# Will this change to a Trainium2 kernel pass its check?

The kernel runs 3 model parts in a row (unet, mamba780, pythia1b) on the 8 cores of one Trainium2 chip. It is written with Tile and Bass and kept as a source tree under src/, which a build step joins into one file. The check builds it, runs it in the instruction-level simulator with the race detector on, and compares the outputs with a reference. The source before the change passes.

## The change

~~~diff
--- a/src/mamba/conv.py
+++ b/src/mamba/conv.py
@@ -27,13 +27,12 @@
     pe, s = k.pe, k.sb
     pe.wait_ge(k.sem("mc.dv"), 2)
     for j in range(4):
-        for q in range(3):
-            at = LEFT - 3 + j + 128 * q
-            mm = pe.matmul(bank[32 * q : 32 * q + 32, 0:128], s["dpg"][:, j], s["uS"][:, 0, at : at + 128], start=(j == 0), stop=(j == 3), tile_position=(0, 32 * q))
+        at = LEFT - 3 + j
+        mm = pe.matmul(bank[0:32, 0:384], s["dpg"][:, j], s["uS"][:, 0, at : at + 384], start=(j == 0), stop=(j == 3), tile_position=(0, 0))
     mm.then_inc(k.sem("mc.pe"), 1)
 def share_send(k, bank):
     s, a, v, ac, dv = k.sb, k.act, k.dve, k.sem("mc.ac"), k.sem("mc.dv")
-    x, e, m = bank[0:96, 0:128], s["pga"][:], s["pgm"][:]
+    x, e, m = bank[0:32, 0:384], s["pga"][:], s["pgm"][:]
     a.wait_ge(k.sem("mc.pe"), 1)
     a.activation(e, x, ACT.Abs).then_inc(ac, 1)
     a.wait_ge(ac, 1)
@@ -48,5 +47,5 @@
     v.tensor_tensor(s["pgs"][:], x, m, ALU.mult).then_inc(dv, 1)
     k.pool.wait_ge(dv, 4)
     for b, name in enumerate(("putT", "getT")):
-        to_all(k, s[name][:], s["pgs"][b : 6 * SHARE : 2, :], "R (j c) t -> S (R c) (j t)", k.sem("mq.in"), k.sem("mg.l"), j=3)
+        to_all(k, s[name][:], s["pgs"][b : 2 * SHARE : 2, :], "R c t -> S (R c) t", k.sem("mq.in"), k.sem("mg.l"))
 
--- a/src/mamba/plan.py
+++ b/src/mamba/plan.py
@@ -19,17 +19,19 @@
 PLAN += pack("UA", 19456, [("wcol", (P, 10), BF), ("pick", (P, 112), BF)])
 PLAN += pack("UA", 2560, [("xrow", (LAST, CH), BF), ("xres", (P, 12, LAST), BF)])
 PLAN += pack("MA", 0, [("sq", (P, CHUNKS, 384), BF)])
+PLAN += pack("MA", 0, [("pga", (32, 384), F32), ("pgm", (32, 384), F32), ("pgs", (32, 384), BF)])
 PLAN += pack("MA", 0, [("sz", (P, 3, MINE), BF), ("mg", (P, 3, MINE), BF), ("gT", (P, 3, 384), BF), ("sqj", (P, MINE), BF)])
 PLAN += pack("MA", 7680, [("Rb", (P, 384), F32), ("uS", (P, 4, 392), BF), ("valT", (P, 3, 384), BF), ("putT", (P, 384), BF), ("getT", (P, 384), BF)])
 PLAN += pack("MA", 16992, [
-    ("dg", (P, 12, 128), BF), ("dpg", (P, 4, 32), BF), ("pga", (96, 128), F32), ("pgm", (96, 128), F32), ("pgs", (96, 128), BF), ("dskip", (P, 3, 128), BF),
+    ("dg", (P, 12, 128), BF), ("dpg", (P, 4, 32), BF), ("dskip", (P, 3, 128), BF),
     ("mvrow", (17, 128), BF), ("trow", (4, 512), BF), ("tpg", (4, 2 * SHARE), BF), ("brow3", (1, 18), BF), ("gcol", (P, 17), F32), ("tapc", (P, 16), F32), ("b18", (P, 18), F32), ("skc", (P, 3), F32), ("rst", (P, 3), F32),
     ("dx", (P, 18), F32), ("dl", (P, 18), F32), ("dt", (P, 18), F32), ("da", (P, 18), F32), ("na", (P, 6), F32), ("nrl", (P, 18), F32),
     ("tot", (P, 18), F32), ("er", (P, 18), F32), ("de", (P, 18), F32), ("et", (P, 18), F32), ("ssq", (P, 3), F32),
     ("rs", (96, 3), F32), ("rs24", (24, 1), F32), ("pickx", (P, 112), F32),
     ("f2", (P, 12), F32), ("f3", (P, 6), F32)])
 PLAN += pack("UG", 12288, [("pb2", (P, CH), BF)])
-PLAN += pack("MA", 16992, [("rxs", (96, 3, 512), BF), ("vald3", (P, MINE), BF)])
+PLAN += pack("MA", 16992, [("rxs", (96, 3, 512), BF)])
+PLAN += pack("MW", 23552, [("vald3", (P, MINE), BF)])
 FIRST = UNET_LOADS
 L_U, L_UX, L_KP, L_Z, L_ZX, L_O = range(FIRST, FIRST + 6)
 LOADS = FIRST + 6
~~~

## Review

The change merges three 128-column matmuls into one of 384 columns, and moves pga, pgm, pgs to MA offset 0 and vald3 to MW offset 23552. What does plan.py place in these regions?

~~~text
$ cat -n src/mamba/plan.py | sed -n '1,80p'
1	from concourse import bass
2	from src.common.arena import pack
3	from src.common.kernel import BF, F32, P
4	from src.mamba.config import CH, CHUNKS, EXTRA, HEADS, INNER, LAST, MINE, ROWS, SHARE, STATE
5	from src.unet.plan import LOADS as UNET_LOADS
6	KC = CHUNKS + EXTRA
7	PLAN = pack("CONST", 4096, [("tri", (P, 128), F32), ("ones_f", (P, 128), F32), ("mask4", (P, 512), BF), ("mask_f", (P, 512), F32)])
8	PLAN += pack("MW", 0, [("wu", (P, KC, MINE), BF), ("wz", (P, KC, MINE), BF), ("wpg", (P, KC, 2 * SHARE), BF), ("wpi", (P, CHUNKS, 2 * SHARE), BF), ("wdt", (P, KC, HEADS), BF)])
9	PLAN += pack("CONST", 1632, [("tri_bf", (P, 128), BF), ("dah", (P, 18), BF), ("dal", (P, 18), BF), ("gT24", (P, 3, 32), BF)])
10	PLAN += pack("MO", 0, [("wor", (P, 3, CH), BF)])
11	PLAN += pack("UG", 0, [("rx", (ROWS, 3, CH), BF), ("r24", (96, 2, CH), BF), ("link", (P, 384), BF), ("put2", (P, 2, 128), BF), ("pb", (P, 2, CH), BF),
12	                       ("ssg24", (LAST, 8), F32), ("ssr", (96, 8, 3), F32)])
13	PLAN += pack("UG", 9216, [("yb", (P, 3, 512), BF)])
14	PLAN += pack("UG", 15360, [("p24", (96, 512), BF)])
15	PLAN += pack("MA", 7680, [("rb", (P, 3, CH), BF)])
16	PLAN += pack("UA", 6400, [
17	    ("E", (P, 18, 128), BF), ("vald", (P, 3, MINE), BF), ("vald2", (P, 2, MINE), BF), ("S1", (P, MINE), BF), ("S2", (P, MINE), BF),
18	    ("ysum", (P, 2, MINE), F32)])
19	PLAN += pack("UA", 19456, [("wcol", (P, 10), BF), ("pick", (P, 112), BF)])
20	PLAN += pack("UA", 2560, [("xrow", (LAST, CH), BF), ("xres", (P, 12, LAST), BF)])
21	PLAN += pack("MA", 0, [("sq", (P, CHUNKS, 384), BF)])
22	PLAN += pack("MA", 0, [("sz", (P, 3, MINE), BF), ("mg", (P, 3, MINE), BF), ("gT", (P, 3, 384), BF), ("sqj", (P, MINE), BF)])
23	PLAN += pack("MA", 7680, [("Rb", (P, 384), F32), ("uS", (P, 4, 392), BF), ("valT", (P, 3, 384), BF), ("putT", (P, 384), BF), ("getT", (P, 384), BF)])
24	PLAN += pack("MA", 16992, [
25	    ("dg", (P, 12, 128), BF), ("dpg", (P, 4, 32), BF), ("pga", (96, 128), F32), ("pgm", (96, 128), F32), ("pgs", (96, 128), BF), ("dskip", (P, 3, 128), BF),
26	    ("mvrow", (17, 128), BF), ("trow", (4, 512), BF), ("tpg", (4, 2 * SHARE), BF), ("brow3", (1, 18), BF), ("gcol", (P, 17), F32), ("tapc", (P, 16), F32), ("b18", (P, 18), F32), ("skc", (P, 3), F32), ("rst", (P, 3), F32),
27	    ("dx", (P, 18), F32), ("dl", (P, 18), F32), ("dt", (P, 18), F32), ("da", (P, 18), F32), ("na", (P, 6), F32), ("nrl", (P, 18), F32),
28	    ("tot", (P, 18), F32), ("er", (P, 18), F32), ("de", (P, 18), F32), ("et", (P, 18), F32), ("ssq", (P, 3), F32),
29	    ("rs", (96, 3), F32), ("rs24", (24, 1), F32), ("pickx", (P, 112), F32),
30	    ("f2", (P, 12), F32), ("f3", (P, 6), F32)])
31	PLAN += pack("UG", 12288, [("pb2", (P, CH), BF)])
32	PLAN += pack("MA", 16992, [("rxs", (96, 3, 512), BF), ("vald3", (P, MINE), BF)])
33	FIRST = UNET_LOADS
34	L_U, L_UX, L_KP, L_Z, L_ZX, L_O = range(FIRST, FIRST + 6)
35	LOADS = FIRST + 6
36	def _rows(dst, src):
37	    by = src.rearrange("(r q) n -> r q n", q=160)
38	    return [(dst[:, 0:8], src.rearrange("(r q) n -> q r n", q=160)[0:128])] + [(dst[:, 8 + h], by[:, 128 + h : 160 : 2]) for h in range(2)]
39	def _extra(dst, src):
40	    last = src[1408:1440].rearrange("(c h) n -> c h n", h=2)
41	    return [(dst[:, 10], src[1280:1408]), (dst[0:96, 11], src[1440:1536]), (dst[0:16, 12:14], last)]
42	def loads(k):
43	    mine = k.ins["mamba780_w_u"][:, bass.ds(k.rank(k.sp) * MINE, MINE)]
44	    return [[_rows(dst, src[0:1280]), _extra(dst, src)] for dst, src in ((k.sb["wu"], mine), (k.sb["wz"], k.ins["mamba780_w_z"]))]
45	def shared(k, eng, x):
46	    return [x[:, bass.ds(k.rank(eng) * SHARE + at, SHARE)] for at in (INNER, INNER + STATE)]
47	def shared_loads(k):
48	    out = []
49	    for b, src in enumerate(shared(k, k.pool, k.ins["mamba780_w_u"])):
50	        dst = k.sb["wpg"][:, :, SHARE * b : SHARE * b + SHARE]
51	        out += _rows(dst, src[0:1280]) + _extra(dst, src)
52	    return out
53	def dt_loads(k):
54	    dst, src = k.sb["wdt"], k.ins["mamba780_w_dt"]
55	    return _rows(dst, src[0:1280]) + _extra(dst, src)
56	def output_loads(k):
57	    by = k.ins["mamba780_w_o"].rearrange("(m p) n -> p m n", p=128)
58	    return [[(k.sb["wor"][:, m], by[:, m]) for m in range(3)]]
59	def vectors(k):
60	    s, ins = k.sb, {x: k.ins[f"mamba780_{x}"] for x in ("g_a", "taps", "dt_bias", "a_log", "skip", "g_o")}
61	    g, r = ins["g_a"], s["mvrow"]
62	    by = g[0:1280].rearrange("(r q) -> r q", q=160)
63	    out = [(r[0:8, :], by[:, 0:128], False)]
64	    out += [(r[8 + h : 9 + h, :].rearrange("o (r c) -> o r c", r=8), by[:, 128 + h : 160 : 2].unsqueeze(0), True) for h in range(2)]
65	    out += [(r[10:11, :], g[1280:1408].unsqueeze(0), False), (r[11:12, 0:96], g[1440:1536].unsqueeze(0), False)]
66	    out += [(r[12 + h : 13 + h, 0:16], g[1408 + h : 1440 : 2].unsqueeze(0), True) for h in range(2)]
67	    out += [(r[14:17, :], ins["g_o"].rearrange("(m p) -> m p", p=128), False)]
68	    mine = ins["taps"][:, bass.ds(k.rank(k.act) * MINE, MINE)]
69	    out += [(s["trow"][:, 0:384], mine, False)] + [(s["tpg"][:, SHARE * b : SHARE * b + SHARE], x, False) for b, x in enumerate(shared(k, k.act, ins["taps"]))]
70	    return out + [(s["brow3"][:, 6 * i : 6 * i + 6], ins[x].unsqueeze(0), False) for i, x in enumerate(("dt_bias", "a_log", "skip"))]
~~~

The diff touches share_send and the function above it in src/mamba/conv.py. Which engines and semaphores does the whole file use around them, and what do the lines say of uS, dpg, putT and getT?

~~~text
$ cat -n src/mamba/conv.py | sed -n '1,60p'
1	from src.common.exchange import to_all
2	from src.common.kernel import ACT, ALU
3	from src.mamba.config import SHARE
4	LEFT = 8
5	BANK = (1, 3, 4, 5)
6	READY = (4, 5, 6, 7)
7	def pad(k):
8	    k.dve.memset(k.sb["gT24"][:], 0.0)
9	    k.dve.memset(k.sb["uS"][:, :, 0:LEFT], 0.0).then_inc(k.sem("mc.dv"), 1)
10	def scale(k, x):
11	    v = k.dve
12	    v.wait_ge(k.sem("mn.dv"), 2)
13	    v.wait_ge(k.sem("mj.pe"), READY[x])
14	    v.tensor_tensor(k.sb["uS"][:, x, LEFT : LEFT + 384], k.ps[BANK[x]][:, 0:384], k.sb["Rb"][:], ALU.mult).then_inc(k.sem("mc.dv"), 1)
15	def taps(k, x):
16	    pe, s = k.pe, k.sb
17	    pe.wait_ge(k.sem("mc.dv"), 4 + x)
18	    for j in range(4):
19	        at = LEFT - 3 + j
20	        mm = pe.matmul(k.ps[BANK[x]][:, 0:384], s["dg"][:, 4 * (x - 1) + j], s["uS"][:, x, at : at + 384], start=(j == 0), stop=(j == 3))
21	    mm.then_inc(k.sem("mc.pe"), 1)
22	def activate(k, x):
23	    a, s = k.act, k.sb
24	    a.wait_ge(k.sem("mc.pe"), 1 + x)
25	    a.activation(s["valT"][:, x - 1], k.ps[BANK[x]][:, 0:384], ACT.Silu).then_inc(k.sem("mc.ac"), 1)
26	def share(k, bank):
27	    pe, s = k.pe, k.sb
28	    pe.wait_ge(k.sem("mc.dv"), 2)
29	    for j in range(4):
30	        for q in range(3):
31	            at = LEFT - 3 + j + 128 * q
32	            mm = pe.matmul(bank[32 * q : 32 * q + 32, 0:128], s["dpg"][:, j], s["uS"][:, 0, at : at + 128], start=(j == 0), stop=(j == 3), tile_position=(0, 32 * q))
33	    mm.then_inc(k.sem("mc.pe"), 1)
34	def share_send(k, bank):
35	    s, a, v, ac, dv = k.sb, k.act, k.dve, k.sem("mc.ac"), k.sem("mc.dv")
36	    x, e, m = bank[0:96, 0:128], s["pga"][:], s["pgm"][:]
37	    a.wait_ge(k.sem("mc.pe"), 1)
38	    a.activation(e, x, ACT.Abs).then_inc(ac, 1)
39	    a.wait_ge(ac, 1)
40	    a.activation(e, e, ACT.Exp, scale=-1.0).then_inc(ac, 1)
41	    a.wait_ge(ac, 2)
42	    a.activation(e, e, ACT.Ln, bias=1.0).then_inc(ac, 1)
43	    v.wait_ge(ac, 3)
44	    v.scalar_tensor_tensor(m, x, 0.0, e, ALU.min, ALU.subtract).then_inc(dv, 1)
45	    a.wait_ge(dv, 3)
46	    a.activation(m, m, ACT.Exp).then_inc(ac, 1)
47	    v.wait_ge(ac, 4)
48	    v.tensor_tensor(s["pgs"][:], x, m, ALU.mult).then_inc(dv, 1)
49	    k.pool.wait_ge(dv, 4)
50	    for b, name in enumerate(("putT", "getT")):
51	        to_all(k, s[name][:], s["pgs"][b : 6 * SHARE : 2, :], "R (j c) t -> S (R c) (j t)", k.sem("mq.in"), k.sem("mg.l"), j=3)
~~~

Lines 26 to 51 show share waiting on mc.dv and share_send using ACT, DVE and pool; plan.py places sz also at MA 0. Open hazards: pga, pgm, pgs against the tiles of sz's row; shifted tiles after dpg against rxs; the row layout sent by to_all. The two files named the tiles but not their other users. Where in src/ are pga, pgm, pgs, vald3, dpg, dskip and rxs used, and where are share and share_send called?

~~~text
$ grep -rnE 'pga|pgm|pgs|vald3|dpg|dskip|rxs|share_send|\bshare\(' src
src/mamba/rows.py:22:    k.act.copy(s["rxs"][:, i], bank[0:96, :]).then_inc(k.sem("mr.rx"), 1)
src/mamba/rows.py:67:    v.scalar_tensor_tensor(s["yb"][0:96, i], bank[0:96, :], s["rs"][:, i : i + 1], s["rxs"][:, i], ALU.mult, ALU.add).then_inc(k.sem("mr.y"), 1)
src/mamba/plan.py:25:    ("dg", (P, 12, 128), BF), ("dpg", (P, 4, 32), BF), ("pga", (96, 128), F32), ("pgm", (96, 128), F32), ("pgs", (96, 128), BF), ("dskip", (P, 3, 128), BF),
src/mamba/plan.py:32:PLAN += pack("MA", 16992, [("rxs", (96, 3, 512), BF), ("vald3", (P, MINE), BF)])
src/mamba/conv.py:26:def share(k, bank):
src/mamba/conv.py:32:            mm = pe.matmul(bank[32 * q : 32 * q + 32, 0:128], s["dpg"][:, j], s["uS"][:, 0, at : at + 128], start=(j == 0), stop=(j == 3), tile_position=(0, 32 * q))
src/mamba/conv.py:34:def share_send(k, bank):
src/mamba/conv.py:36:    x, e, m = bank[0:96, 0:128], s["pga"][:], s["pgm"][:]
src/mamba/conv.py:48:    v.tensor_tensor(s["pgs"][:], x, m, ALU.mult).then_inc(dv, 1)
src/mamba/conv.py:51:        to_all(k, s[name][:], s["pgs"][b : 6 * SHARE : 2, :], "R (j c) t -> S (R c) (j t)", k.sem("mq.in"), k.sem("mg.l"), j=3)
src/mamba/ssd.py:46:    v.tensor_tensor(heads(s["vald3"][:]), turned(k, 0), over(s["f3"], 0, HEAD), ALU.mult).then_inc(dv, 1)
src/mamba/ssd.py:59:    terms = ((0, s["vald3"][:]), (1, s["vald2"][:, 1])) if n == 2 else ((0, s["vald2"][:, 0]),)
src/mamba/ssd.py:70:        pe.matmul(bank[:, 128 * m : 128 * m + 128], s["valT"][:, m, 128 * c : 128 * c + 128], s["dskip"][:, m], start=(m == 0), stop=False, skip_group_check=True)
src/mamba/prep.py:56:        out, ones = (s["dg"][:, i], s["eye_bf"][:]) if i < 12 else (s["dpg"][:, i - 12], s["pick"][:, 80:112])
src/mamba/prep.py:59:        mm = v.tensor_scalar(s["dskip"][:, m], s["eye_bf"][:], s["skc"][:, m : m + 1], None, ALU.mult)
src/pythia/norm.py:39:        v.tensor_tensor(t[:, a:b], x[:, 0 : b - a], s["pgain"][:, 2 * i, a:b], ALU.mult).then_inc(done, 1)
src/pythia/norm.py:41:        v.tensor_tensor(h[:, a:b], t[:, a:b], s["pgain"][:, 2 * i + 1, a:b], ALU.add).then_inc(done, 1)
src/pythia/plan.py:13:    ("xT", (P, CHUNKS, TOK), BF), ("ha", (P, CHUNKS, TOK), BF), ("hm", (P, CHUNKS, TOK), BF), ("pgain", (P, 4, CHUNKS, TOK), BF), ("pt1", (P, CHUNKS, TOK), BF),
src/pythia/prep.py:46:        k.dve.tensor_copy(k.sb["pgain"][:, i], src).then_inc(k.sem("pg.dv"), 1)
src/schedule.py:82:    m_conv.share(k, b[2])
src/schedule.py:83:    m_conv.share_send(k, b[2])
~~~

The lines so far name CHUNKS, MINE, SHARE and EXTRA without values. What are their values in src/mamba/config.py?

~~~text
$ grep -rnE . src/mamba/config.py
1:POS, BLOCKS, CH, INNER, STATE = 384, 3, 1536, 3072, 128
2:HEADS, HEAD = 6, 64
3:MINE = HEADS * HEAD
4:LAST = 24
5:ROWS = 16
6:CHUNKS = 10
7:EXTRA = 4
8:FOLD = ((0, 10, 128), (1, 11, 96), (8, 12, 16), (9, 13, 16))
9:SHARE = STATE // 8
10:EPS = 1e-5
11:MASK = -(2.0**100)
12:EIGHT = ("core_a", "core_b", "hbm")
13:SHARD = {f"mamba780_{x}": (None, EIGHT) for x in ("w_z", "w_dt")}
14:SHARD |= {"mamba780_w_o": (EIGHT, None)}
15:SHARD |= {f"mamba780_{x}": (EIGHT,) for x in ("dt_bias", "a_log", "skip", "g_o")}
~~~

Schedule lines 82 and 83 pass b[2] to share and share_send: what stands after them in src/schedule.py?

~~~text
$ cat -n src/schedule.py | sed -n '81,160p'
81	    decay.cumulate(k, b[0])
82	    m_conv.share(k, b[2])
83	    m_conv.share_send(k, b[2])
84	    decay.fades(k, 0, b[7], "mn.dv", 1)
85	    decay.fades(k, 1, b[0], "md.dv", 8)
86	    decay.fades(k, 2, b[6], "mn.dv", 2)
87	    for x in (1, 2):
88	        m_conv.scale(k, x)
89	    decay.fades(k, 3, b[7], "mf.ac", 4)
90	    decay.fades(k, 4, b[0], "mf.ac", 8)
91	    decay.factors(k)
92	    load_table(k, SILU)
93	    k.pe.wait_ge(k.sem("un.y"), 4)
94	    proj.channels(k, b[5], 256)
95	    m_conv.scale(k, 3)
96	    rows.residual(k)
97	    output.send_rows(k, y0)
98	    stream.issue_by(k.pool, k.sem("w.qkv"), pythia.attention(k, "kv"))
99	    rows.repeat(k)
100	    for x in (1, 2, 3):
101	        m_conv.taps(k, x)
102	        m_conv.activate(k, x)
103	    k.pe.wait_ge(k.sem("mf.ac"), 16)
104	    ssd.link(k, b[7])
105	    ssd.turn(k)
106	    ssd.values(k)
107	    proj.gate(k, b[6], 2, "mf.ac", 12)
108	    gate.silu(k, 2, b[6])
109	    ssd.late_values(k, 1)
110	    ssd.state(k, 2, b[0])
111	    ssd.state_copy(k, 2, b[0])
112	    ssd.inside(k, 2, b[1])
113	    ssd.late_values(k, 0)
114	    ssd.carried_pe(k, 2, b[2])
115	    ssd.carried_dve(k, 2, b[2])
116	    ssd.state(k, 1, b[3])
117	    ssd.inside(k, 1, b[5])
118	    ssd.inside(k, 0, b[4])
119	    gate.gate(k, 2, b[1])
120	    ssd.state_copy(k, 1, b[3])
121	    rows.spread(k, 0, b[2], (k.sem("ms.dv"), 11))
122	    gate.turn(k, 2, b[6])
123	    m_output.partial24(k, b[7])
124	    ssd.carried_pe(k, 1, b[0])
125	    k.pe.wait_ge(k.sem("mg.dv"), 1)
126	    k.pe.wait_ge(k.sem("mr.rx"), 1)
127	    m_output.residual_rows(k, b[1], b[2])
128	    proj.gate(k, b[3], 1, "ms.dv", 12)
129	    gate.silu(k, 1, b[3])
130	    ssd.carried_dve(k, 1, b[0])
131	    gate.gate(k, 1, b[5])
132	    m_output.residual_turn(k, b[2])
133	    proj.gate(k, b[6], 0, "mg.t", 2)
134	    gate.silu(k, 0, b[6])
135	    gate.turn(k, 1, b[3])
136	    gate.gate(k, 0, b[4])
137	    rows.spread(k, 1, b[7], (k.sem("mo.p24"), 1))
138	    rows.spread(k, 2, b[1], (k.sem("mo.x"), 3))
139	    rows.partial_pe(k, 0, b[0], (k.sem("ms.dv"), 13))
140	    rows.copy(k, 0, b[0])
141	    gate.turn(k, 0, b[6])
142	    load_table(k, SQRT)
143	    rows.squares_send(k)
144	    rows.partial_pe(k, 1, b[7], (k.sem("mr.rx"), 2))
145	    rows.copy(k, 1, b[7])
146	    p_prep.gains(k)
147	def pythia_layer(k, y1):
148	    b = k.ps
149	    k.sp.wait_ge(k.sem("mj.pe"), 10)
150	    k.sp.wait_ge(k.sem("mg.r24"), 64)
151	    stream.issue(k, pythia.L_PO, pythia.out(k) + pythia.down(k, 0) + pythia.down(k, 1))
152	    k.pe.wait_ge(k.sem("mg.t"), 4)
153	    m_output.sum24(k, b[6])
154	    rows.partial_pe(k, 2, b[2], (k.sem("mo.x"), 4))
155	    rows.copy(k, 2, b[2])
156	    rows.partial_pe(k, 3, b[5], (k.sem("mg.dv"), 2))
157	    rows.copy(k, 3, b[5])
158	    rows.partial_send(k, 0)
159	    p_norm.mean(k, b[6][:, 312:336])
160	    rows.partial_pe(k, 4, b[1], (k.sem("mr.rx"), 3))
~~~

The schedule calls gate.gate after share_send, which sends pgs by to_all. pgs would span MA 3072 to 3840, which is mg index 1. What does to_all in src/common/exchange.py do with the pattern and j, and does mg.l tell that pgs was read?

~~~text
$ cat -n src/common/exchange.py | sed -n '1,80p'
1	from concourse.replica_groups import get_cc_xor_peer_info
2	from src.common.kernel import CORES
3	PIECES = 64
4	def to_all(k, dst, src, pattern, arrived, local, **sizes):
5	    return k.pool.remote_dma_broadcast_einops(dst, src, remote_sem=arrived, local_sem=local, repeat=pattern, sizes=sizes or None)
6	def deal(k, dst, src, pattern, arrived, local):
7	    return k.pool.remote_dma_broadcast_einops(dst, src, remote_sem=arrived, local_sem=local, rearrange=pattern)
8	def arrival(k, n, piece):
9	    return k.sem(f"ag{n % 2}{piece}")
10	def sent(k, n):
11	    return k.sem(f"agl{n % 2}"), PIECES * (n // 2 + 1)
12	def gather160(k, n, buf, wide, fold, cut, sem, value):
13	    width = wide.shape[1]
14	    js = width // 128
15	    local = k.sem(f"agl{n % 2}")
16	    def straight(piece, a, b):
17	        to_all(k, buf[:, 0:8, a:b], wide[:, a:b], "R p t -> S p R t", arrival(k, n, piece), local)
18	    k.pool.wait_ge(sem, value - 1)
19	    straight("A", 0, cut)
20	    k.pool.wait_ge(sem, value)
21	    for h in range(2):
22	        to_all(k, buf[:, 8 + h, 0:width], fold[h : 32 * js : 2, :], "R (j c) t -> S (R c) (j t)", arrival(k, n, "F"), local, j=js)
23	    straight("B", cut, width)
24	def engines(rank):
25	    mask = get_cc_xor_peer_info(rank, rank).peer_dma_mask
26	    return [e for e in range(16) if mask >> e & 1]
27	GAIN = sum(len(engines(r)) for r in range(1, CORES))
28	def to_rank0(k, moves, sem):
29	    for arm in k.pool.switch_core_id(n=128):
30	        r = arm.logical % CORES
31	        if r == 0:
32	            k.pool.nop()
33	            continue
34	        peer = get_cc_xor_peer_info(arm.logical, r)
35	        assert peer.peer_dma_mask == sum(1 << e for e in engines(r))
36	        todo = moves(r)
37	        for i, (dst, src) in enumerate(todo):
38	            mask = sum(1 << e for e in engines(r)[i :: len(todo)])
39	            k.pool.remote_dma(dst, src, k.sem(sem), k.sem("p2p"), peer.peer_pid, peer.peer_routing_id, mask)
40	def on_rank0_wait(k, sem, value, ready):
41	    for arm in k.pool.switch_core_id(n=128):
42	        if arm.logical % CORES == 0:
43	            k.pool.wait_ge(k.sem(sem), value)
44	        else:
45	            k.pool.nop()
46	    k.pool.nop().then_inc(k.sem(ready), 1)
47	def sends_done(k, calls):
48	    for arm in k.pool.switch_core_id(n=128):
49	        r = arm.logical % CORES
50	        if r:
51	            k.pool.wait_ge(k.sem("p2p"), calls * len(engines(r)))
52	        else:
53	            k.pool.nop()
~~~

The schedule showed gate.silu, gate.gate and gate.turn after share_send. Which engine writes sz, mg, sqj and gT in src/mamba/gate.py, and after which waits?

~~~text
$ cat -n src/mamba/gate.py | sed -n '1,60p'
1	from src.common.kernel import ACT, ALU, BF
2	from src.common.turn import columns, turn as turn_blocks
3	from src.mamba.config import MINE
4	from src.mamba.ssd import CARRIED_DV, INSIDE
5	def silu(k, c, bank):
6	    k.act.wait_ge(k.sem("mj.pe"), 10 - c)
7	    k.act.activation(k.sb["sz"][:, c], bank[:, 0:MINE], ACT.Silu, scale=k.sb["rst"][:, c : c + 1]).then_inc(k.sem("mg.ac"), 1)
8	def gate(k, c, bank):
9	    s, v, a = k.sb, k.dve, k.act
10	    v.wait_ge(k.sem("ms.pe"), INSIDE[c])
11	    v.wait_ge(k.sem("mg.ac"), 3 - c)
12	    y = bank[:, 0:MINE]
13	    if c:
14	        v.wait_ge(k.sem("ms.dv"), CARRIED_DV[c])
15	        v.tensor_tensor(s["ysum"][:, c - 1], y, s["ysum"][:, c - 1], ALU.add).then_inc(k.sem("mg.dv"), 1)
16	        v.wait_ge(k.sem("mg.dv"), 3 - c)
17	        y = s["ysum"][:, c - 1]
18	    v.tensor_tensor(s["mg"][:, c], y, s["sz"][:, c], ALU.mult).then_inc(k.sem("mg.out"), 1)
19	    a.wait_ge(k.sem("mg.out"), 3 - c)
20	    if c < 2:
21	        a.wait_ge(k.sem("mg.sq"), 2 - c)
22	    a.activation(s["sqj"][:], s["mg"][:, c], ACT.Square, accum_out=s["ssq"][:, c : c + 1]).then_inc(k.sem("mg.sq"), 1)
23	def turn(k, c, bank):
24	    s, pe, v, n = k.sb, k.pe, k.dve, 3 - c
25	    b = bank[:].bitcast(BF)
26	    pe.wait_ge(k.sem("mg.out"), n)
27	    turn_blocks(k, zip(columns(b, 3), columns(s["mg"][:, c], 3))).then_inc(k.sem("mg.pe"), 1)
28	    v.wait_ge(k.sem("mg.pe"), n)
29	    src = b[:, 0:384].rearrange("p (m t) -> p m t", m=3)
30	    gain = s["gcol"][:, 14:17].unsqueeze(2)
31	    if c == 2:
32	        v.tensor_tensor(s["gT24"][:, :, 0:24], src[:, :, 104:128], gain.to_broadcast([128, 3, 24]), ALU.mult).then_inc(k.sem("mg.t"), 1)
33	    v.tensor_tensor(s["gT"][:, :, 128 * c : 128 * c + 128], src, gain.to_broadcast([128, 3, 128]), ALU.mult).then_inc(k.sem("mg.t"), 1)
~~~

The grep showed vald3 written at ssd.py line 46 and read at line 59. Which waits stand around that write and read, and who waits for putT and getT?

~~~text
$ cat -n src/mamba/ssd.py | sed -n '1,80p'
1	from src.common.kernel import ALU, BF
2	from src.mamba.config import HEAD, HEADS, MINE
3	INSIDE, CARRIED_PE, CARRIED_DV = {2: 5, 1: 8, 0: 9}, {2: 6, 1: 10}, {2: 11, 1: 13}
4	FIRST_DV = {2: 6, 1: 8, 0: 10}
5	STATE_DV, STATE_PE, COPIED_DV = {2: 5, 1: 7}, {2: 4, 1: 7}, {2: 9, 1: 12}
6	def heads(ap):
7	    return ap.rearrange("p (h e) -> p h e", h=HEADS)
8	def over(col, c, n):
9	    return col[:, HEADS * c : HEADS * c + HEADS].unsqueeze(2).to_broadcast([128, HEADS, n])
10	def link(k, bank):
11	    s, pe, a, v = k.sb, k.pe, k.act, k.dve
12	    pe.wait_ge(k.sem("mq.in"), 32)
13	    for c in range(3):
14	        t = slice(128 * c, 128 * c + 128)
15	        mm = pe.matmul(bank[:, t], s["putT"][:, t], s["getT"][:, t])
16	    mm.then_inc(k.sem("ms.pe"), 1)
17	    a.wait_ge(k.sem("ms.pe"), 1)
18	    a.copy(s["link"][:], bank[:, 0:384]).then_inc(k.sem("ms.ac"), 1)
19	    v.wait_ge(k.sem("ms.ac"), 1)
20	    v.wait_ge(k.sem("mf.ac"), 18)
21	    for c in (2, 1, 0):
22	        e = s["E"][:, 6 * c : 6 * c + 6]
23	        v.tensor_tensor(e, e, s["link"][:, 128 * c : 128 * c + 128].unsqueeze(1).to_broadcast([128, HEADS, 128]), ALU.mult).then_inc(k.sem("ms.dv"), 1)
24	def turn(k):
25	    s, pe, sp = k.sb, k.pe, k.sem("ms.pe")
26	    b4, b5, eye = k.ps[4][:].bitcast(BF), k.ps[5][:].bitcast(BF), s["eye_bf"]
27	    pe.wait_ge(k.sem("mc.ac"), 7)
28	    pe.wait_ge(k.sem("mq.in"), 32)
29	    for c in range(3):
30	        for m in range(3):
31	            dst = (b4[:, 512 * c : 512 * c + 384] if c < 2 else b5[:, 0:384])[:, 128 * m : 128 * m + 128]
32	            mm = pe.transpose(dst, s["valT"][:, m, 128 * c : 128 * c + 128], eye[:])
33	        if c == 1:
34	            mm.then_inc(sp, 1)
35	    for c in range(2):
36	        mm = pe.transpose(b5[:, 512 + 128 * c : 640 + 128 * c], s["putT"][:, 128 * c : 128 * c + 128], eye[:])
37	    mm.then_inc(sp, 1)
38	def turned(k, c):
39	    b4, b5 = k.ps[4][:].bitcast(BF), k.ps[5][:].bitcast(BF)
40	    return heads(b4[:, 512 * c : 512 * c + 384] if c < 2 else b5[:, 0:384])
41	def values(k):
42	    s, v, a, sp, dv = k.sb, k.dve, k.act, k.sem("ms.pe"), k.sem("ms.dv")
43	    a.wait_ge(sp, 3)
44	    a.copy(s["put2"][:].rearrange("p c n -> p (c n)"), k.ps[5][:].bitcast(BF)[:, 512:768]).then_inc(k.sem("ms.ac"), 1)
45	    v.wait_ge(sp, 2)
46	    v.tensor_tensor(heads(s["vald3"][:]), turned(k, 0), over(s["f3"], 0, HEAD), ALU.mult).then_inc(dv, 1)
47	    v.tensor_tensor(heads(s["vald2"][:, 1]), turned(k, 1), over(s["f2"], 1, HEAD), ALU.mult).then_inc(dv, 1)
48	    v.wait_ge(k.sem("ms.ac"), 2)
49	    v.tensor_tensor(heads(s["vald"][:, 2]), turned(k, 2), over(s["dt"], 2, HEAD), ALU.mult).then_inc(dv, 1)
50	def late_values(k, c):
51	    s, v, dv = k.sb, k.dve, k.sem("ms.dv")
52	    if c == 1:
53	        v.tensor_tensor(heads(s["vald2"][:, 0]), turned(k, 0), over(s["f2"], 0, HEAD), ALU.mult).then_inc(dv, 1)
54	    v.tensor_tensor(heads(s["vald"][:, c]), turned(k, c), over(s["dt"], c, HEAD), ALU.mult).then_inc(dv, 1)
55	def state(k, n, bank):
56	    s, pe = k.sb, k.pe
57	    pe.wait_ge(k.sem("ms.dv"), STATE_DV[n])
58	    pe.wait_ge(k.sem("ms.ac"), 2)
59	    terms = ((0, s["vald3"][:]), (1, s["vald2"][:, 1])) if n == 2 else ((0, s["vald2"][:, 0]),)
60	    for c, val in terms:
61	        mm = pe.matmul(bank[:, 0:MINE], s["put2"][:, c], val, start=(c == 0), stop=(c == n - 1))
62	    mm.then_inc(k.sem("ms.pe"), 1)
63	def state_copy(k, n, bank):
64	    k.dve.wait_ge(k.sem("ms.pe"), STATE_PE[n])
65	    k.dve.tensor_copy(k.sb[f"S{n}"][:], bank[:, 0:MINE]).then_inc(k.sem("ms.dv"), 1)
66	def inside(k, c, bank):
67	    s, pe = k.sb, k.pe
68	    pe.wait_ge(k.sem("ms.dv"), FIRST_DV[c])
69	    for m in range(3):
70	        pe.matmul(bank[:, 128 * m : 128 * m + 128], s["valT"][:, m, 128 * c : 128 * c + 128], s["dskip"][:, m], start=(m == 0), stop=False, skip_group_check=True)
71	    for h in range(HEADS):
72	        mm = pe.matmul(bank[:, HEAD * h : HEAD * h + HEAD], s["E"][:, 6 * c + h], s["vald"][:, c, HEAD * h : HEAD * h + HEAD],
73	                       start=False, stop=(h == HEADS - 1), skip_group_check=True)
74	    mm.then_inc(k.sem("ms.pe"), 1)
75	def carried_pe(k, c, bank):
76	    k.pe.wait_ge(k.sem("ms.dv"), COPIED_DV[c])
77	    k.pe.matmul(bank[:, 0:MINE], k.sb["getT"][:, 128 * c : 128 * c + 128], k.sb[f"S{c}"][:]).then_inc(k.sem("ms.pe"), 1)
78	def carried_dve(k, c, bank):
79	    k.dve.wait_ge(k.sem("ms.pe"), CARRIED_PE[c])
80	    k.dve.tensor_tensor(heads(k.sb["ysum"][:, c - 1]), heads(bank[:, 0:MINE]), over(k.sb["er"], c, HEAD), ALU.mult).then_inc(k.sem("ms.dv"), 1)
~~~

Where in src/ are sections opened, semaphores mg.l and mq.in waited on, and putT and getT used?

~~~text
$ grep -rnE 'section\(|mg\.l"|mq\.in|"kp"|"putT"|"getT"|"warm"|"sq"|pk\.ac' src
src/mamba/norm.py:7:    y, sq = k.sb["yT"], k.sb["sq"]
src/mamba/norm.py:21:            mm = pe.matmul(bank[:, i : i + 1], s["sq"][:, ch, 128 * i : 128 * i + 128], s["wcol"][:, ch : ch + 1], start=(ch == 0), stop=(ch == 9))
src/mamba/output.py:38:    here, sent = k.sem("mg.r24"), k.sem("mg.l")
src/mamba/rows.py:10:    deal(k, s["rx"][:, :, 0:1280], s["xt"][:, 0:3], "R (S a) i c -> S a i (R c)", k.sem("mr.x"), k.sem("mg.l"))
src/mamba/rows.py:28:        deal(k, k.sb["ssr"][32 * n : 32 * n + ROWS], k.sb["ssq"][:], "R (S a) i -> S a R i", k.sem("mr.s"), k.sem("mg.l"))
src/mamba/plan.py:21:PLAN += pack("MA", 0, [("sq", (P, CHUNKS, 384), BF)])
src/mamba/plan.py:23:PLAN += pack("MA", 7680, [("Rb", (P, 384), F32), ("uS", (P, 4, 392), BF), ("valT", (P, 3, 384), BF), ("putT", (P, 384), BF), ("getT", (P, 384), BF)])
src/mamba/conv.py:50:    for b, name in enumerate(("putT", "getT")):
src/mamba/conv.py:51:        to_all(k, s[name][:], s["pgs"][b : 6 * SHARE : 2, :], "R (j c) t -> S (R c) (j t)", k.sem("mq.in"), k.sem("mg.l"), j=3)
src/mamba/ssd.py:12:    pe.wait_ge(k.sem("mq.in"), 32)
src/mamba/ssd.py:15:        mm = pe.matmul(bank[:, t], s["putT"][:, t], s["getT"][:, t])
src/mamba/ssd.py:28:    pe.wait_ge(k.sem("mq.in"), 32)
src/mamba/ssd.py:36:        mm = pe.transpose(b5[:, 512 + 128 * c : 640 + 128 * c], s["putT"][:, 128 * c : 128 * c + 128], eye[:])
src/mamba/ssd.py:77:    k.pe.matmul(bank[:, 0:MINE], k.sb["getT"][:, 128 * c : 128 * c + 128], k.sb[f"S{c}"][:]).then_inc(k.sem("ms.pe"), 1)
src/pythia/output.py:34:    deal(k, s["rv"][:], s["po"][:].rearrange("p c t -> p (c t)"), "R p (S f) -> S p R f", k.sem("po.r"), k.sem("mg.l"))
src/pythia/output.py:49:    to_all(k, s["y2row"][:], s["y2s"][:], "R p c -> S p (R c)", k.sem("po.y"), k.sem("mg.l"))
src/pythia/plan.py:7:PLAN += pack("MA", 0, [("kp", (P, TOK, HEAD), BF)])
src/pythia/plan.py:27:    return [_thirds(k.sb["kp"], past, (0, 8, 16, 24))]
src/pythia/attention.py:10:    pe.wait_ge(k.sem("pk.ac"), 6)
src/pythia/prep.py:31:    s, pe, a, kp, ka = k.sb, k.pe, k.act, k.sem("pk.pe"), k.sem("pk.ac")
src/pythia/prep.py:38:            mm = pe.transpose(bank[:, 128 * i : 128 * i + 128], s["kp"][:, b0 + i, 128 * m : 128 * m + 128], s["eye_bf"][:])
src/schedule.py:68:    k.pe.wait_ge(k.sem("pk.ac"), 6)
src/schedule.py:209:    k.pool.wait_ge(k.sem("mg.l"), 16 * 12)
src/schedule.py:222:    with arena.section(k, "unet"):
src/schedule.py:224:    with arena.section(k, "mamba", [("y0.ok", [y0]), *((f"y1.{j}", [y1[j]]) for j in range(3))]):
src/common/warm.py:3:        k.pe.matmul(bank[:], k.sb["eye_bf"][:], k.sb["warm"][:])
src/common/arena.py:27:def section(k, name, ready=(), engines=("pe", "act", "dve", "pool", "sp")):
src/unet/plan.py:51:    ("warm", (P, 512), BF, "MA", 26496),
src/unet/load.py:47:    v.memset(s["warm"][:], 0.0)
~~~

to_all increments mg.l locally, and the lines of src/ seen wait for mg.l at schedule line 209. mg index 1 is written by DVE at gate.py line 18, exactly on pgs bytes 3072 to 3840. Does output.py line 38 wait for mg.l or for another core before that?

~~~text
$ cat -n src/mamba/output.py | sed -n '1,80p'
1	from src.common.exchange import to_all
2	from src.common.kernel import ALU, AXIS, BF
3	from src.common.roots import by_act
4	from src.common.stream import loaded
5	from src.common.turn import columns, turn
6	from src.mamba.config import EPS, INNER, LAST
7	from src.mamba.plan import L_O
8	def residual_rows(k, bank_a, bank_b):
9	    s, a = k.sb, k.act
10	    wide, fold, x = bank_a[:].bitcast(BF), bank_b[:].bitcast(BF), s["xrow"]
11	    rows = columns(wide[0:LAST], 8) + columns(fold[0:LAST], 2)
12	    turn(k, [(dst, s["yT"][:, ch, 384 - LAST : 384]) for ch, dst in enumerate(rows)]).then_inc(k.sem("mo.xp"), 1)
13	    by = x[:, 0:1280].rearrange("p (r q) -> p r q", q=160)
14	    a.wait_ge(k.sem("mo.xp"), 1)
15	    a.copy(by[:, :, 0:128], wide[0:LAST, 0:1024].rearrange("p (r q) -> p r q", q=128))
16	    for h in range(2):
17	        a.copy(by[:, :, 128 + h : 160 : 2], fold[0:LAST, 128 * h : 128 * h + 128].rearrange("p (r c) -> p r c", r=8)).then_inc(k.sem("mo.x"), 1)
18	    a.wait_ge(k.sem("mo.x"), 2)
19	    a.copy(x[:, 1280:1536], x[:, 0:256]).then_inc(k.sem("mo.x"), 1)
20	def residual_turn(k, bank):
21	    s, pe, a, x = k.sb, k.pe, k.act, k.sb["xrow"]
22	    turned = bank[:].bitcast(BF)[:, 0 : 12 * LAST]
23	    pe.wait_ge(k.sem("mo.x"), 3)
24	    turn(k, zip(columns(turned, 12, LAST), columns(x[:], 12))).then_inc(k.sem("mo.xp"), 1)
25	    a.wait_ge(k.sem("mo.xp"), 2)
26	    a.copy(s["xres"][:].rearrange("p c t -> p (c t)"), turned).then_inc(k.sem("mo.x"), 1)
27	def partial24(k, bank):
28	    s, pe, a, p = k.sb, k.pe, k.act, k.pool
29	    pe.wait_ge(*loaded(k, L_O))
30	    pe.wait_ge(k.sem("mg.t"), 1)
31	    for m in range(3):
32	        for n in range(3):
33	            mm = pe.matmul(bank[32 * n : 32 * n + 32, :], s["gT24"][:, m], s["wor"][:, m, 512 * n : 512 * n + 512], start=(m == 0), stop=(m == 2),
34	                           tile_position=(0, 32 * n))
35	    mm.then_inc(k.sem("mo.pe24"), 1)
36	    a.wait_ge(k.sem("mo.pe24"), 1)
37	    a.copy(s["p24"][:], bank[0:96, :]).then_inc(k.sem("mo.p24"), 1)
38	    here, sent = k.sem("mg.r24"), k.sem("mg.l")
39	    p.wait_ge(k.sem("mg.sq"), 1)
40	    to_all(k, s["ssg24"][:].unsqueeze(2), s["ssq"][128 - LAST : 128, 2:3], "R p i -> S p R i", here, sent)
41	    p.wait_ge(k.sem("mo.p24"), 1)
42	    for n in range(3):
43	        to_all(k, s["r24"][:, :, 512 * n : 512 * n + 512], s["p24"][32 * n : 32 * n + LAST, :], "R (h a) c -> S (R a) h c", here, sent, h=2)
44	def sum24(k, bank):
45	    s, pe, v, dv = k.sb, k.pe, k.dve, k.sem("mo.dv24")
46	    bank_s = bank[:, 12 * LAST : 13 * LAST]
47	    pe.wait_ge(k.sem("mg.r24"), 64)
48	    for ch in range(12):
49	        for h in range(2):
50	            mm = pe.matmul(bank[:, LAST * ch : LAST * ch + LAST], s["r24"][:, h, 128 * ch : 128 * ch + 128], s["pick"][0:96, 32 + 24 * h : 56 + 24 * h],
51	                           start=(h == 0), stop=(h == 1))
52	    mm.then_inc(k.sem("mo.pe24"), 1)
53	    v.wait_ge(k.sem("mg.r24"), 64)
54	    v.tensor_reduce(s["rs24"][:], s["ssg24"][:], AXIS.X, ALU.add).then_inc(dv, 1)
55	    v.wait_ge(dv, 1)
56	    v.tensor_scalar(s["dgs"][:], s["eye"][0:LAST, 0:LAST], s["rs24"][:], None, ALU.mult).then_inc(dv, 1)
57	    pe.wait_ge(dv, 2)
58	    pe.matmul(bank_s, s["ones_f"][0:LAST, :], s["dgs"][:]).then_inc(k.sem("mo.pe24"), 1)
59	    v.wait_ge(k.sem("mo.pe24"), 3)
60	    v.tensor_scalar(s["rsb"][:], bank_s, 1.0 / INNER, EPS, ALU.mult, ALU.add).then_inc(dv, 1)
61	    by_act(k, s["rsb"][:], dv, 3, k.sem("mo.rs"), 1)
62	    v.wait_ge(dv, 4)
63	    y = bank[:, 0 : 12 * LAST].rearrange("p (c t) -> p c t", t=LAST)
64	    v.tensor_tensor(s["xf"][:], y, s["rsb"][:].unsqueeze(1).to_broadcast([128, 12, LAST]), ALU.mult).then_inc(dv, 1)
65	    v.wait_ge(dv, 5)
66	    v.wait_ge(k.sem("mo.x"), 4)
67	    v.tensor_tensor(s["xT"][:, 0:12], s["xf"][:], s["xres"][:], ALU.add).then_inc(dv, 1)
~~~

Schedule line 209 waits for mg.l at 16 times 12. What else is in the tail of src/schedule.py?

~~~text
$ cat -n src/schedule.py | sed -n '160,235p'
160	    rows.partial_pe(k, 4, b[1], (k.sem("mr.rx"), 3))
161	    rows.copy(k, 4, b[1])
162	    rows.squares_scale(k)
163	    p_norm.variance(k, b[6][:, 336:360])
164	    load_table(k, EXP)
165	    rows.partial_pe(k, 5, b[3], (k.sem("mg.t"), 3))
166	    rows.copy(k, 5, b[3])
167	    rows.partial_send(k, 1)
168	    rows.partial_pe(k, 6, b[7], rows.copied(k, 1))
169	    rows.copy(k, 6, b[7])
170	    rows.partial_pe(k, 7, b[0], rows.copied(k, 0))
171	    rows.copy(k, 7, b[0])
172	    p_norm.affine(k, 0, "ha")
173	    p_norm.affine(k, 1, "hm")
174	    p_output.begin(k)
175	    for i, out in enumerate((b[4][:, 0:48], b[4][:, 48:96], b[6][:, 0:48])):
176	        p_qkv.project(k, i, out)
177	    rows.partial_pe(k, 8, b[2], rows.copied(k, 2))
178	    rows.copy(k, 8, b[2])
179	    rows.partial_send(k, 2)
180	    on_rank0_wait(k, "un.rows", GAIN, "y0.ok")
181	    k.pe.wait_ge(*rows.copied(k, 7))
182	    p_qkv.finish(k, b[4][:, 0:96], b[6][:, 0:48], b[0])
183	    p_attention.scores(k, b[3], b[1])
184	    p_attention.softmax(k, b[1])
185	    ffn.up(k, b[0], range(0, 4))
186	    k.pe.wait_ge(k.sem("pq.dv"), 3)
187	    p_attention.turn(k, b[3], b[4])
188	    p_attention.mix(k, b[6])
189	    ffn.up(k, b[0], range(4, 8))
190	    load_table(k, GELU)
191	    ffn.gelu(k, b[0])
192	    for j, bank in ((0, b[2]), (1, b[7])):
193	        rows.finish(k, j, bank, rows.copied(k, 8))
194	        rows.send(k, y1[j], j)
195	    p_output.partial(k, b[1])
196	    p_output.send(k, b[1])
197	def last_rows(k, y1):
198	    b = k.ps
199	    rows.finish(k, 2, b[5])
200	    rows.send(k, y1[2], 2)
201	    p_output.reduce_dve(k)
202	    rows.stored(k, 0)
203	    rows.stored(k, 1)
204	    p_output.rows(k, b[0])
205	    rows.stored(k, 2)
206	    k.pool.wait_ge(k.sem("po.y"), 16)
207	    for n in (3, 4):
208	        k.pool.wait_ge(*sent(k, n))
209	    k.pool.wait_ge(k.sem("mg.l"), 16 * 12)
210	    k.pool.wait_ge(k.sem("mr.l"), 16 * 3)
211	    sends_done(k, 4)
212	def store(k, out, dram):
213	    with k.tc.If(k.rank(k.sp) == 0):
214	        k.nc.sync.dma_start(out=out, in_=dram)
215	def run(k):
216	    arena.place(k, unet.PLAN)
217	    arena.place(k, mamba.PLAN)
218	    arena.place(k, pythia.PLAN)
219	    arena.banks(k)
220	    y0 = k.nc.dram_tensor("y0_rows", [512, 1280], BF)
221	    y1 = [k.nc.dram_tensor(f"y1_rows{j}", [128, 1536], BF) for j in range(3)]
222	    with arena.section(k, "unet"):
223	        unet_layer(k)
224	    with arena.section(k, "mamba", [("y0.ok", [y0]), *((f"y1.{j}", [y1[j]]) for j in range(3))]):
225	        mamba_stream(k, y0)
226	        mamba_layer(k, y0)
227	        pythia_layer(k, y1)
228	        last_rows(k, y1)
229	        k.sp.wait_ge(*stream.loaded(k, pythia.L_DN1))
230	    with k.tc.manual_schedule(engines={mybir.EngineType.SP}):
231	        for half in (slice(0, 640), slice(640, 1280)):
232	            store(k, k.outs[0][:, half], y0[:, half])
233	        for j, i in enumerate(rows.BLOCKS):
234	            store(k, k.outs[1][128 * i : 128 * i + 128], y1[j][:, :])
235	        k.nc.sync.dma_start(out=k.outs[2], in_=k.sb["y2row"][:])
~~~

The src grep shows mg.l waited at schedule line 209 alone, output.py lines 38 to 43 only send on it. Does the changed kernel pass the check?

## Verdict

1. The change moves pga, pgm, pgs to MA bytes 0-1536, 1536-3072, 3072-3840, widens the share matmul and moves vald3 to MW 23552.
2. rxs ends at 20064, where dg ends and dpg starts. uS columns end at 392, its width. Rows b::2 of 32 give 16 rows of 384 values, the same values. Closed.
3. sz against pga and pgm: activate waits for mc.pe 2, taps(1) on PE waits for mc.dv 5, after both DVE operations of share_send. Closed.
4. pgs against mg index 1 (2304+768=3072 to 3840): Pool's two broadcasts read pgs and count on mg.l. Before, pgs stood in dg's row, between pgm and dskip. Now gate(k, 1) writes mg on DVE after ms.pe, mg.ac, ms.dv and mg.dv.
5. Their chain holds mq.in 32, which shows arrivals on this core, not that the other seven received this core's pgs. mg.l is waited for at schedule.py line 209, far later; mg.r24 64 on DVE comes in sum24, also later.
6. The unordered read and write weigh most: data race.

Forecast: data race.

## The check

~~~text
tile_stack_unet_mamba780_pythia1b.py: 39 modules, 1947 lines
E   concourse.bass_interp.WorkerRaceCondition: Worker process crashed during simulation: 1 (exit code 1), 3 (exit code 1), 4 (exit code 1), 5 (exit code 1), 6 (exit code 1), 7 (exit code 1), 8 (exit code 1)
E   Worker 1 raised bass_rust.RaceCondition: Single-core race (core 0)
E   WRITE(timed_kernel/mg_184) without proper synchronization with prior op READ(timed_kernel/pgs_182) that updates mg_l to 16, but this WRITE only waited on mg_l >= 0. The prior op reads the source of core 0's remote-DMA group 20: 7 of 8 directions arrived; core 0 semaphore 176: arrival value 2, this WRITE is ordered after 32; core 4 semaphore 176: arrival value 20, this WRITE is ordered after 0; core 3 semaphore 176: arrival value 20, this WRITE is ordered after 0; core 2 semaphore 176: arrival value 20, this WRITE is ordered after 0; core 5 semaphore 176: arrival value 24, this WRITE is ordered after 0; core 6 semaphore 176: arrival value 20, this WRITE is ordered after 0; core 7 semaphore 176: arrival value 22, this WRITE is ordered after 0 (semaphore values counted in increments since the start of the program).
E   Prior Instruction I-1915 :  PL RemoteDMABroadcastHostgenTriggerAnt wait:S[unet_pe]>=1 out=[dt.bfloat16@timed_kernel/putT_190_set:[[384, 128], [1, 384]]] in=[dt.bfloat16@timed_kernel/pgs_182_set:[[768, 16], [1, 384]]] contiguous_bytes=768 remote_sem=176 remote_sem_name=mq_in local_sem_update=SyncUpdate(sync_type='semaphore', id=177, ant_name='mg_l', update_mode='sem-add-imm', update_value=16, update_reg=None) src_stride_d=0 src_stride_i=524288 src_stride_j=0 dst_stride_s=4194304 dst_stride_i=262144 dst_stride_j=0 dim_i=16 dim_j=1 dst_shared=False cce=0 cce_dtype=0 replica_group_size=8 port_peer_only=False  layer=timed_kernel
E   Current Instruction I-2474 : DVE TensorTensor wait:S[mg_dv]>=2 out=[dt.bfloat16@timed_kernel/mg_184_set+384:[[1152, 128], [1, 384]]] in=[dt.float32@timed_kernel/ysum_174_set:[[768, 128], [1, 384]], dt.bfloat16@timed_kernel/sz_183_set+384:[[1152, 128], [1, 384]]] op=AluOpType.mult  update:S[mg_out]++1 layer=timed_kernel
E   Prior READ AP: PhysicalAccessPattern(ap=[[768, 16], [1, 384]], offset=0, dtype=dt.bfloat16, dynamic_ap_info=None, memref='timed_kernel/pgs_182', memsetref='timed_kernel/pgs_182_set', shape_register=None, bass_ap=None)
E   Current WRITE AP: PhysicalAccessPattern(ap=[[1152, 128], [1, 384]], offset=384, dtype=dt.bfloat16, dynamic_ap_info=None, memref='timed_kernel/mg_184', memsetref='timed_kernel/mg_184_set', shape_register=None, bass_ap=None)
E   Shadow view of prior READ:1502
E   Shadow view of current WRITE:1344
E   Prior Instruction Traceback:
E     File "test_sim_stack_unet_mamba780_pythia1b.py", line 1161, in test_tile_stack_unet_mamba780_pythia1b
E       _rtest()
E     File "test_sim_stack_unet_mamba780_pythia1b.py", line 867, in test_tile_stack_unet_mamba780_pythia1b
E       _ret = tile_stack_unet_mamba780_pythia1b_kernel(tc, ins, outs)
E     File "src/main.py:9, in tile_stack_unet_mamba780_pythia1b_kernel
E       schedule__run(common_kernel__Kernel(tc, ins, outs))
E     File "src/schedule.py:226, in schedule__run
E       schedule__mamba_layer(k, y0)
E     File "src/schedule.py:83, in schedule__mamba_layer
E       mamba_conv__share_send(k, b[2])
E     File "src/mamba/conv.py:50, in mamba_conv__share_send
E       common_exchange__to_all(k, s[name][:], s["pgs"][b : 2 * mamba_config__SHARE : 2, :], "R c t -> S (R c) t", k.sem("mq.in"), k.sem("mg.l"))
E     File "src/common/exchange.py:5, in common_exchange__to_all
E       return k.pool.remote_dma_broadcast_einops(dst, src, remote_sem=arrived, local_sem=local, repeat=pattern, sizes=sizes or None)
E     File "concourse/bass.py", line 830, in remote_dma_broadcast_einops
E   Current Instruction Traceback:
E     File "test_sim_stack_unet_mamba780_pythia1b.py", line 1161, in test_tile_stack_unet_mamba780_pythia1b
E       _rtest()
E     File "test_sim_stack_unet_mamba780_pythia1b.py", line 867, in test_tile_stack_unet_mamba780_pythia1b
E       _ret = tile_stack_unet_mamba780_pythia1b_kernel(tc, ins, outs)
E     File "src/main.py:9, in tile_stack_unet_mamba780_pythia1b_kernel
E       schedule__run(common_kernel__Kernel(tc, ins, outs))
E     File "src/schedule.py:226, in schedule__run
E       schedule__mamba_layer(k, y0)
E     File "src/schedule.py:131, in schedule__mamba_layer
E       mamba_gate__gate(k, 1, b[5])
E     File "src/mamba/gate.py:18, in mamba_gate__gate
E       v.tensor_tensor(s["mg"][:, c], y, s["sz"][:, c], common_kernel__ALU.mult).then_inc(k.sem("mg.out"), 1)
E   caused by RuntimeError: in instruction I-2474: OpDebugInfo(OpDebugInfoData { op_name: None, tensorizer_id: None, filename: Some("tile_stack_unet_mamba780_pythia1b.py"), lineno: Some(416), bass_funcname: Some("mamba_gate__gate"), kernel_name: Some("test_tile_stack_unet_mamba780_pythia1b:timed_kernel"), 
E   (The other workers' errors are in this exception's `raised`, and on stderr.)
1 failed
~~~

## Finding the cause

The verdict held: the output names the WRITE of mg by DVE against the READ of pgs by the mq.in broadcast, with mg_l awaited at 0 of 16. The try asks whether a place for pgs that mg does not cover removes this race and lets the kernel pass.

The race detector names I-1915, the putT broadcast of conv.py line 50, which reads pgs and adds 16 to mg_l, and I-2474, the DVE write of mg index 1 at gate.py line 18. The change put pga, pgm and pgs at MA 0, in the new line of plan.py: 1536 + 1536 = 3072 is where pgs starts, and 2304 + 768 = 3072 is where mg index 1 starts. The write is ordered after 32 on mq_in of core 0 but after 0 on that of cores 2 to 7, and 7 of 8 directions had arrived (core 1 is not listed), so nothing orders the write after all the reads of pgs. The wait for mg.l stands at schedule.py line 209, after this write. Before, pgs had its own bytes between pgm and dskip.

~~~diff
--- a/src/mamba/plan.py
+++ b/src/mamba/plan.py
@@ -19,11 +19,11 @@
 PLAN += pack("UA", 19456, [("wcol", (P, 10), BF), ("pick", (P, 112), BF)])
 PLAN += pack("UA", 2560, [("xrow", (LAST, CH), BF), ("xres", (P, 12, LAST), BF)])
 PLAN += pack("MA", 0, [("sq", (P, CHUNKS, 384), BF)])
-PLAN += pack("MA", 0, [("pga", (32, 384), F32), ("pgm", (32, 384), F32), ("pgs", (32, 384), BF)])
+PLAN += pack("MA", 0, [("pga", (32, 384), F32), ("pgm", (32, 384), F32)])
 PLAN += pack("MA", 0, [("sz", (P, 3, MINE), BF), ("mg", (P, 3, MINE), BF), ("gT", (P, 3, 384), BF), ("sqj", (P, MINE), BF)])
 PLAN += pack("MA", 7680, [("Rb", (P, 384), F32), ("uS", (P, 4, 392), BF), ("valT", (P, 3, 384), BF), ("putT", (P, 384), BF), ("getT", (P, 384), BF)])
 PLAN += pack("MA", 16992, [
-    ("dg", (P, 12, 128), BF), ("dpg", (P, 4, 32), BF), ("dskip", (P, 3, 128), BF),
+    ("dg", (P, 12, 128), BF), ("dpg", (P, 4, 32), BF), ("pgs", (32, 384), BF), ("dskip", (P, 3, 128), BF),
     ("mvrow", (17, 128), BF), ("trow", (4, 512), BF), ("tpg", (4, 2 * SHARE), BF), ("brow3", (1, 18), BF), ("gcol", (P, 17), F32), ("tapc", (P, 16), F32), ("b18", (P, 18), F32), ("skc", (P, 3), F32), ("rst", (P, 3), F32),
     ("dx", (P, 18), F32), ("dl", (P, 18), F32), ("dt", (P, 18), F32), ("da", (P, 18), F32), ("na", (P, 6), F32), ("nrl", (P, 18), F32),
     ("tot", (P, 18), F32), ("er", (P, 18), F32), ("de", (P, 18), F32), ("et", (P, 18), F32), ("ssq", (P, 3), F32),
~~~

The kernel likely passes. pgs takes MA 20320 to 21088, behind rxs, which ends at 20064, and ahead of dskip. pga and pgm stay at MA 0, where mc.dv and mc.pe order them before sz and mg. The wide matmul and vald3 in MW stay.

~~~text
tile_stack_unet_mamba780_pythia1b.py: 39 modules, 1947 lines
Relative error of output 0 in the simulator: 2.766e-03
Relative error of output 1 in the simulator: 4.561e-03
Relative error of output 2 in the simulator: 5.539e-03
1 passed
~~~

The fix was run again with one part left out at a time (lines of the changed kernel):
- src/mamba/plan.py:22: not needed, the check passes without it.
- src/mamba/plan.py:26: needed, the last part left.

What is left of the fix, which passes:

~~~diff
--- a/src/mamba/plan.py
+++ b/src/mamba/plan.py
@@ -23,7 +23,7 @@
 PLAN += pack("MA", 0, [("sz", (P, 3, MINE), BF), ("mg", (P, 3, MINE), BF), ("gT", (P, 3, 384), BF), ("sqj", (P, MINE), BF)])
 PLAN += pack("MA", 7680, [("Rb", (P, 384), F32), ("uS", (P, 4, 392), BF), ("valT", (P, 3, 384), BF), ("putT", (P, 384), BF), ("getT", (P, 384), BF)])
 PLAN += pack("MA", 16992, [
-    ("dg", (P, 12, 128), BF), ("dpg", (P, 4, 32), BF), ("dskip", (P, 3, 128), BF),
+    ("dg", (P, 12, 128), BF), ("dpg", (P, 4, 32), BF), ("pgs", (32, 384), BF), ("dskip", (P, 3, 128), BF),
     ("mvrow", (17, 128), BF), ("trow", (4, 512), BF), ("tpg", (4, 2 * SHARE), BF), ("brow3", (1, 18), BF), ("gcol", (P, 17), F32), ("tapc", (P, 16), F32), ("b18", (P, 18), F32), ("skc", (P, 3), F32), ("rst", (P, 3), F32),
     ("dx", (P, 18), F32), ("dl", (P, 18), F32), ("dt", (P, 18), F32), ("da", (P, 18), F32), ("na", (P, 6), F32), ("nrl", (P, 18), F32),
     ("tot", (P, 18), F32), ("er", (P, 18), F32), ("de", (P, 18), F32), ("et", (P, 18), F32), ("ssq", (P, 3), F32),
~~~

## Why

In src/mamba/plan.py the change placed pgs at MA bytes 3072 to 3840, which mg index 1 also covers. The putT broadcast in src/mamba/conv.py reads pgs and adds 16 to mg.l; DVE later writes mg at line 18 of src/mamba/gate.py. The RaceCondition says that this write was ordered after 32 on core 0's mq.in, but after 0 on those of cores 2 to 7 and after 0 on mg.l. The wait for mg.l stands at line 209 of src/schedule.py, behind the write. With pgs between dpg and dskip the check passed, while pga, pgm, vald3 and the wide matmul stayed as changed, which bears this out.

In these runs the kernel passed with pgs in bytes that mg did not cover, and failed where mg overwrote pgs with the broadcasts' mg.l increments not yet awaited.

Read before the verdict: src/mamba/plan.py:1-80, src/mamba/conv.py:1-60, src/schedule.py:81-160, src/common/exchange.py:1-80, src/mamba/gate.py:1-60, src/mamba/ssd.py:1-80, src/mamba/output.py:1-80, src/schedule.py:160-235.
